# Will this change to a Trainium2 kernel pass its check?

The kernel runs 3 model parts in a row (fnetb, mingru, cerebras) on the 8 cores of one Trainium2 chip. It is written with Tile and Bass and kept as a source tree under src/, which a build step joins into one file. The check builds it, runs it in the instruction-level simulator with the race detector on, and compares the outputs with a reference. The source before the change passes.

## The change

~~~diff
--- a/src/common/ready.py
+++ b/src/common/ready.py
@@ -1,3 +1,4 @@
+from concourse import mybir
 from src.common import ring
 def warm(core, n, i=7):
     ident, out = core.mem["ident"][:], ring.take(core, i)[:, 0:128]
@@ -6,6 +7,10 @@
 def spare(core):
     core.dve.by(core.DVE.memset(core.mem["spare"][:], 0.0))
     core.holds(core.dve, core.mem["spare"])
+def preload_pool(core):
+    c, t = core, core.mem["hello"][:, 0:8]
+    c.pool.by(c.POOL.tensor_tensor(t, t, t, op=mybir.AluOpType.mult))
+    c.holds(c.pool, core.mem["hello"])
 def preload(core, function):
     c, spare = core, core.mem["spare"]
     c.act.by(c.ACT.activation(spare[:, 1:2], spare[:, 0:1], function))
--- a/src/schedule.py
+++ b/src/schedule.py
@@ -7,7 +7,7 @@
 from src.common.core import Core
 from src.common.flip import flip
 from src.common.held import Late, Places
-from src.common.ready import preload, spare, warm
+from src.common.ready import preload, preload_pool, spare, warm
 from src.common.tick import wait, waits
 from src.fnetb import angles, columns, config as fnetb, down, finish, tables, tokens, up
 from src.mingru import carry, config as mingru, gates, out, scan, sides, trail, up as gated
@@ -94,6 +94,7 @@
     c.keys.flip("dd")
     ready = sums.share(c, 1, mem["xt1"], flipped)
     send_rows(c, 0)
+    preload_pool(c)
     c.holds(c.dve, mem["keep"])
     c.holds(c.act, mem["keep"])
     preload(c, F.Sigmoid)
@@ -109,7 +110,6 @@
     received = carry.receive(c)
     c.keys.flip("aaaa")
     counts = trail.trail(c, carry.combine(c, received), prepared)
-    warm(c, 10)
     c.stream.pump()
     product = lambda s: out.product(c, s, "go", 6, lambda f: (c.dve, counts[s, f]), "out_bias")
     sums.send(c, 2, product(1))
~~~

## Review

The change adds a Pool multiply in place on the tile "hello" and removes one warm call. Where in src/ is "hello" named, and where is it placed?

~~~text
$ grep -rnE hello src
src/common/consts.py:5:    "ident32": ("const", 0, (128, 128), F32), "ident": ("const", 512, (128, 128), BF), "ones": ("const", 1984, (1, 128), BF), "hello": ("const", 2240, (16, 16), BF),
src/common/exchange.py:26:        self.hello = tick("hello")
src/common/exchange.py:77:        c, t = self.core, self.core.mem["hello"]
src/common/exchange.py:81:        send = lambda arm, rank: self.transfer(arm, rank ^ 1, self.hello, t[:, 8:16], t[:, 0:8])
src/common/exchange.py:83:            c.POOL.wait_ge(self.hello.sem, 16)
~~~

The grep named "hello" as a const tile at offset 2240, shape 16 by 16 in BF, and as a tick in src/common/exchange.py, used at lines 77 to 83. Who writes and sends the tile there, into which columns, and what does Pool wait for?

~~~text
$ cat -n src/common/exchange.py | sed -n '1,80p'
1	from concourse.libnrt import PhysicalAddress
2	from concourse.replica_groups import get_dma_mask_from_physical, logical_to_physical_core_id
3	from src.common.tick import Tick, wait
4	ARMS = 128
5	def route(arm, rank):
6	    there = PhysicalAddress.from_phys(logical_to_physical_core_id(arm.logical - arm.logical % 8 + rank))
7	    return dict(pid=there.pnc, routing_id=there.rid, dma_engine_mask=get_dma_mask_from_physical(arm.pa.phys, there.phys))
8	def engines(to):
9	    return bin(to["dma_engine_mask"]).count("1")
10	def share_out(arm, rank):
11	    to, narrow = route(arm, rank), min(route(arm, r)["dma_engine_mask"] for r in range(8))
12	    if to["dma_engine_mask"] != narrow:
13	        to["dma_engine_mask"] &= ~narrow
14	    assert engines(to) == 8, to
15	    return to
16	class Links:
17	    def __init__(self, core):
18	        tick = lambda name: Tick(core.tc, name, fresh=True)
19	        self.core = core
20	        self.sent, self.lent, self.cast, self.read = (tick(n) for n in ("sent", "lent", "cast", "read"))
21	        self.pair, self.shared = ([tick(f"{n}{e}") for e in range(4)] for n in ("pair", "shared"))
22	        self.ends, self.mix, self.x = (tick(n) for n in ("ends_in", "mix_in", "x_in"))
23	        self.hidden = [tick(f"hidden_in{n}") for n in range(4)]
24	        self.rows, self.stats, self.slices = (tick(n) for n in ("rows_in", "stats_in", "slices_in"))
25	        self.calm = tick("calm")
26	        self.hello = tick("hello")
27	        self.root = [tick(f"root{i}") for i in range(3)]
28	        self.reads = dict.fromkeys(range(8), 0)
29	        self.waited = dict.fromkeys(range(8), 0)
30	    def to_pair(self, arrived, read, theirs, mine):
31	        c = self.core
32	        for arm in c.POOL.switch_core_id(n=ARMS):
33	            c.POOL.remote_dma(theirs, mine, arrived.sem, read.sem, **route(arm, arm.logical % 8 ^ 1))
34	        arrived.arrives(16)
35	        read.arrives(16)
36	        return c.pool.by(c.POOL.nop())
37	    def gather(self, arrived, theirs, mine, settle=True, pattern="R p f -> S p R f"):
38	        c, G = self.core, self.core.POOL
39	        G.remote_dma_broadcast_einops(theirs, mine, arrived.sem, self.cast.sem, repeat=pattern)
40	        self.cast.arrives(G.remote_dma_broadcast_local_sem_inc)
41	        arrived.arrives(16)
42	        if settle:
43	            wait(G, *self.cast.now)
44	        c.pool.by(G.nop())
45	    def arms(self, send, landed=None):
46	        c, after = self.core, dict(self.reads)
47	        for arm in c.POOL.switch_core_id(n=ARMS):
48	            rank = arm.logical % 8
49	            after[rank] = self.reads[rank] + send(arm, rank)
50	            if landed:
51	                if after[rank] > self.waited[rank]:
52	                    c.POOL.wait_ge(self.read.sem, after[rank])
53	                landed(rank)
54	        self.reads = after
55	        if landed:
56	            self.waited = dict(after)
57	        return c.pool.by(c.POOL.nop())
58	    def transfer(self, arm, rank, arrived, theirs, mine, by=route):
59	        to = by(arm, rank)
60	        self.core.POOL.remote_dma(theirs, mine, arrived.sem, self.read.sem, **to)
61	        return engines(to)
62	    def fan_out(self, arrived, theirs, mine, await_=()):
63	        G, transfer = self.core.POOL, self.transfer
64	        def send(arm, rank):
65	            return sum(transfer(arm, r, arrived, theirs, mine(r), share_out) for r in range(8)) if rank == 0 else 0
66	        def landed(rank):
67	            for tick in await_:
68	                G.wait_ge(tick.sem, 8)
69	        return self.arms(send, landed if await_ else None)
70	    def calm_down(self):
71	        self.arms(lambda arm, rank: 0, lambda rank: self.core.POOL.nop().then_inc(self.calm.sem, 1) if rank else None)
72	    def to_root(self, i, theirs, mine):
73	        G, arrived = self.core.POOL, self.root[i]
74	        send = lambda arm, rank: self.transfer(arm, 0, arrived, theirs(rank), mine)
75	        return self.arms(send, lambda rank: G.wait_ge(arrived.sem, 96) if rank == 0 else None)
76	    def greet(self, after):
77	        c, t = self.core, self.core.mem["hello"]
78	        v = c.dve.by(c.DVE.memset(t[:, 0:8], 0.0))
79	        wait(c.POOL, c.dve, v)
80	        wait(c.POOL, *after)
~~~

Line 78 has DVE zero columns 0 to 8 of "hello", and line 79 has Pool wait for it; line 81 sends that slice to columns 8 to 16 of the pair core. Does greet wait for its own send to be read before it ends?

~~~text
$ cat -n src/common/exchange.py | sed -n '76,140p'
76	    def greet(self, after):
77	        c, t = self.core, self.core.mem["hello"]
78	        v = c.dve.by(c.DVE.memset(t[:, 0:8], 0.0))
79	        wait(c.POOL, c.dve, v)
80	        wait(c.POOL, *after)
81	        send = lambda arm, rank: self.transfer(arm, rank ^ 1, self.hello, t[:, 8:16], t[:, 0:8])
82	        def landed(rank):
83	            c.POOL.wait_ge(self.hello.sem, 16)
84	            if rank == 0:
85	                c.POOL.nop().then_inc(self.calm.sem, 1)
86	        self.arms(send, landed)
87	        c.marks["calm"] = (self.calm, self.calm.arrives(1))
88	        c.holds(c.dve, t)
89	        c.holds(c.pool, t)
~~~

In the schedule, where the change adds a call right after send_rows(c, 0) and removes warm(c, 10), where does greet stand?

~~~text
$ cat -n src/schedule.py | sed -n '1,75p'
1	from concourse import mybir
2	from src import plan
3	from src.cerebras import config as cerebras, dense, finish as last, heads, intake, mix, out as output, prepare, scores, weights, widen
4	from src.cerebras.keys import BANKS, Keys
5	from src.common import consts, norm, sums
6	from src.common.arena import BF
7	from src.common.core import Core
8	from src.common.flip import flip
9	from src.common.held import Late, Places
10	from src.common.ready import preload, spare, warm
11	from src.common.tick import wait, waits
12	from src.fnetb import angles, columns, config as fnetb, down, finish, tables, tokens, up
13	from src.mingru import carry, config as mingru, gates, out, scan, sides, trail, up as gated
14	F = mybir.ActivationFunctionType
15	def run(tc, ins, outs):
16	    c = Core(tc, ins, outs)
17	    plan.place(c)
18	    plan.stream(c)
19	    c.turned, c.keys, c.pairs, c.scanned = [], Keys(c), 0, [0, 0]
20	    c.parts = [[c.nc.dram_tensor(f"gather{i}{n}", [256, 768], BF) for n in range(4)] for i in (0, 1)]
21	    c.third = c.nc.dram_tensor("gather2", [128, 1536], BF)
22	    with c.section("all layers"):
23	        fnet_layer(c)
24	        gates_part(c)
25	        gated_part(c)
26	        attention(c, hand_over(c))
27	        dense_part(c)
28	    stores = [(outs[i][256 * n : 256 * n + 256, :], part[:, :]) for i, parts in enumerate(c.parts) for n, part in enumerate(parts)]
29	    for some in (stores[:1], stores[1:7], stores[7:], [(outs[2][:, :], c.third[:, :])]):
30	        store(c, some)
31	def store(c, pairs):
32	    for arm in c.tc.SwitchCoreId([mybir.EngineType.SP], n=128):
33	        if arm.logical % 8 == 0:
34	            for out, source in pairs:
35	                c.SP.dma_start(out=out, in_=source, max_dma_last_dim=1536)
36	def send_rows(c, i):
37	    v = c.links.to_root(i, lambda r: c.parts[i][r // 2][128 * (r % 2) : 128 * (r % 2) + 128, :], c.mem["keep"][:])
38	    c.rows_sent = (c.pool, v)
39	    c.holds(c.pool, c.mem["keep"], *c.parts[i])
40	def fnet_layer(c):
41	    consts.load(c)
42	    tables.load(c)
43	    c.stream.pump()
44	    consts.build(c)
45	    c.places = Places(c.DVE, c.DVE.partition_id())
46	    c.late = Late(c.POOL, c.POOL.partition_id())
47	    warm(c, 36)
48	    c.links.greet(c.table[1].now)
49	    spare(c)
50	    angles.turn(c, 0)
51	    angles.turn(c, 1)
52	    for k in range(8):
53	        if k + 2 < 8:
54	            angles.turn(c, k + 2)
55	        tokens.add(c, k)
56	    ready = tokens.evacuate(c)
57	    sums.send(c, 0, columns.product(c, 1, ready))
58	    columns.product(c, 0, ready)
59	    c.columns.build(0)
60	    preload(c, F.Gelu_apprx_tanh)
61	    summed = sums.receive(c, 0)
62	    c.stream.pump()
63	    xt = c.mem["xt0"]
64	    ready = turn_over(c, 0, summed, fnetb.EPS, True, xt, fnetb.GAIN, fnetb.BIAS, idle=16)
65	    hid = up.up(c, xt, ready, lambda: (tables.spread_rows(c), prepare.build(c)))
66	    c.stream.pump()
67	    sums.send(c, 1, down.product(c, 1, xt, hid[1]))
68	    c.columns.build(1)
69	    gates.biases(c)
70	    down.product(c, 0, xt, hid[0])
71	def turn_over(c, e, ready, eps, centred, xt, gain, bias=None, keep=None, idle=0):
72	    pieces = norm.halves(c)
73	    v = norm.stats(c, pieces, eps, centred, ready, keep)
74	    warm(c, idle)
75	    if centred:
~~~

Lines 86 to 89 of src/common/exchange.py showed greet ending in arms and holds, and lines 47 to 49 of src/schedule.py put greet after warm and before spare. What stands on Pool around the added multiply, and what surrounds the removed warm?

~~~text
$ cat -n src/schedule.py | sed -n '71,150p'
71	def turn_over(c, e, ready, eps, centred, xt, gain, bias=None, keep=None, idle=0):
72	    pieces = norm.halves(c)
73	    v = norm.stats(c, pieces, eps, centred, ready, keep)
74	    warm(c, idle)
75	    if centred:
76	        d, a = norm.scale(c, pieces, centred, v)
77	        flipped = flip(c, xt, [(c.dve, d), (c.act, a)], c.mem["rows"], c.mem["ident"], gain, bias)
78	    else:
79	        flipped = flip(c, xt, [(c.dve, norm.diagonal(c, v)), (c.act, c.kept)], keep, c.mem["diag"], gain)
80	    warm(c, 12)
81	    return sums.share(c, e, xt, flipped)
82	def gates_part(c):
83	    mem = c.mem
84	    summed = sums.receive(c, 1)
85	    c.stream.pump()
86	    c.keys.flip("aaaa")
87	    v = norm.stats(c, norm.halves(c), fnetb.EPS, True, summed)
88	    kept = finish.rows(c, v)
89	    c.keys.flip("aaaa")
90	    v = finish.mean_square(c, kept, mingru.EPS)
91	    c.keys.flip("a")
92	    warm(c, 28)
93	    flipped = flip(c, mem["xt1"], [(c.dve, norm.diagonal(c, v))], mem["keep"], mem["diag"], mingru.GAIN)
94	    c.keys.flip("dd")
95	    ready = sums.share(c, 1, mem["xt1"], flipped)
96	    send_rows(c, 0)
97	    c.holds(c.dve, mem["keep"])
98	    c.holds(c.act, mem["keep"])
99	    preload(c, F.Sigmoid)
100	    gates.forget_and_feed(c, mem["xt1"], 0, ready[0])
101	    begun = sides.begin(c, mem["xt1"])
102	    gates.forget_and_feed(c, mem["xt1"], 1, ready[1])
103	    joined = carry.join(c, scan.ends(c))
104	    sided = sides.end(c, mem["xt1"], begun)
105	    carry.exchange(c, joined)
106	    c.stream.pump()
107	    prepared = trail.prepare(c, sided)
108	    c.keys.flip("aaaaaa")
109	    received = carry.receive(c)
110	    c.keys.flip("aaaa")
111	    counts = trail.trail(c, carry.combine(c, received), prepared)
112	    warm(c, 10)
113	    c.stream.pump()
114	    product = lambda s: out.product(c, s, "go", 6, lambda f: (c.dve, counts[s, f]), "out_bias")
115	    sums.send(c, 2, product(1))
116	    product(0)
117	def gated_part(c):
118	    mem = c.mem
119	    c.keys.flip("adadadada")
120	    summed = sums.receive(c, 2)
121	    c.stream.pump()
122	    wait(c.ACT, *c.rows_sent)
123	    ready = turn_over(c, 2, summed, mingru.EPS, False, mem["xt0"], mingru.MLP_GAIN, keep=mem["keep"], idle=24)
124	    counts = gated.up(c, mem["xt0"], ready)
125	    c.stream.pump()
126	    product = lambda s: out.product(c, s, "md", 8, lambda f: (c.dve, counts[f // 2, s]))
127	    sums.send(c, 3, product(1))
128	    product(0)
129	    c.keys.flip("adadad")
130	def hand_over(c):
131	    summed = sums.receive(c, 3)
132	    a, d = sums.copy(c, 0, c.mem["keep"], [n for _, n in summed])
133	    wait(c.POOL, *c.links.cast.now)
134	    wait(c.POOL, c.act, a)
135	    wait(c.POOL, c.dve, d)
136	    keep = c.mem["keep"]
137	    c.stream.pump()
138	    of = lambda t, r: t[64 * (r % 2) : 64 * (r % 2) + 64]
139	    c.links.fan_out(c.links.rows, c.mem["row_in"][:], lambda r: of(keep[:], r))
140	    counted = norm.stats(c, [keep[:, 0:384], keep[:, 384:768]], cerebras.EPS, True, [(c.act, a), (c.dve, d)])
141	    wait(c.POOL, c.dve, counted)
142	    stat = c.mem["stat"][:, 0:4]
143	    v = c.links.fan_out(c.links.stats, c.mem["stat_in"][:, 0:4], lambda r: of(stat, r), (c.links.rows, c.links.stats))
144	    c.sliced = c.links.fan_out(c.links.slices, c.mem["x_slice"][:], lambda r: keep[:, 192 * (r % 4) : 192 * (r % 4) + 192], (c.links.slices,))
145	    c.holds(c.pool, *c.names("keep", "row_in", "x_slice", "stat", "stat_in"))
146	    c.holds(c.dve, keep)
147	    return v
148	def attention(c, arrived):
149	    mem = c.mem
150	    send_rows(c, 1)
~~~

In src/common/ready.py, what do warm, spare and preload write, and through which slots does warm go?

~~~text
$ cat -n src/common/ready.py | sed -n '1,30p'
1	from src.common import ring
2	def warm(core, n, i=7):
3	    ident, out = core.mem["ident"][:], ring.take(core, i)[:, 0:128]
4	    for _ in range(n):
5	        core.PE.matmul(out, lhsT=ident, rhs=ident, start=True, stop=True)
6	def spare(core):
7	    core.dve.by(core.DVE.memset(core.mem["spare"][:], 0.0))
8	    core.holds(core.dve, core.mem["spare"])
9	def preload(core, function):
10	    c, spare = core, core.mem["spare"]
11	    c.act.by(c.ACT.activation(spare[:, 1:2], spare[:, 0:1], function))
12	    c.holds(c.act, spare)
~~~

In src/common/tick.py, what does by attach to an instruction, which the new multiply would also carry on Pool, and how is a wait made?

~~~text
$ cat -n src/common/tick.py | sed -n '1,40p'
1	class Tick:
2	    def __init__(self, tc, name, fresh=False):
3	        self.sem = tc.alloc_semaphore(name, fresh=fresh)
4	        self.name, self.n, self.base, self.seen = name, 0, 0, {}
5	    def by(self, ins, k=1):
6	        ins.then_inc(self.sem, k)
7	        self.n += k
8	        return self.n
9	    def arrives(self, k):
10	        self.n += k
11	        return self.n
12	    @property
13	    def now(self):
14	        return self, self.n
15	def wait(eng, tick, value):
16	    if value > max(tick.base, tick.seen.get(id(eng), 0)):
17	        eng.wait_ge(tick.sem, value - tick.base)
18	        tick.seen[id(eng)] = value
19	def waits(eng, pairs):
20	    for tick, value in pairs:
21	        wait(eng, tick, value)
~~~

Beyond the text of warm in src/common/ready.py, its slots come from ring.take. In src/common/ring.py, what does take wait for and release, so that the removal of the warm with ten matmuls can be weighed?

~~~text
$ cat -n src/common/ring.py | sed -n '1,60p'
1	from src.common.tick import waits
2	def take(core, i):
3	    waits(core.PE, core.evacuated[i])
4	    return core.bank[i]
5	def done(core, i, tick):
6	    core.evacuated[i] = [tick.now]
7	    core.holds(tick, core.bank[i])
~~~

Ring.take waits PE on core.evacuated, and Tick.by adds one to c.pool. Hazards named: the greet read of columns 0 to 8, c.pool counts, and PE waits or bank 7 data lost with warm. In src/mingru/trail.py, what are the Pool and DVE steps and the counts they give?

~~~text
$ cat -n src/mingru/trail.py | sed -n '1,50p'
1	from concourse import mybir
2	from src.common.tick import wait
3	A = mybir.AluOpType
4	POOLED = 4
5	def prepare(core, sided):
6	    c, mem, counts = core, core.mem, []
7	    for eng, tick, chunks in ((c.DVE, c.dve, range(POOLED)), (c.POOL, c.pool, range(POOLED, 6))):
8	        wait(eng, c.act, sided)
9	        for f in chunks:
10	            for name in ("product", "state"):
11	                t = mem[name][:, f, :]
12	                ins = eng.tensor_tensor(t, t, mem["side"][:, f, :], op=A.mult)
13	        counts.append(tick.by(ins))
14	        c.holds(tick, *c.names("product", "state", "side"))
15	    return counts
16	def trail(core, carried, prepared):
17	    c, mem, V = core, core.mem, core.DVE
18	    wait(V, c.dve, max(carried, prepared[0]))
19	    counts = {}
20	    for s in (1, 0):
21	        at = slice(128 * s, 128 * s + 128)
22	        for f in range(6):
23	            if f == POOLED:
24	                wait(V, c.pool, prepared[1])
25	            ins = V.scalar_tensor_tensor(mem["hidden"][:, f, at], mem["product"][:, f, at], mem["carry"][:, s, f : f + 1], mem["state"][:, f, at], op0=A.mult, op1=A.add)
26	            counts[s, f] = c.dve.by(ins)
27	    c.holds(c.dve, *c.names("product", "state", "carry", "hidden"))
28	    c.free["values, second half"] = [c.dve.now]
29	    return counts
~~~

In src/common/sums.py, which waits stand before PE writes banks 2 and 3 in product(1), and what does Pool do in share, send and receive?

~~~text
$ cat -n src/common/sums.py | sed -n '1,70p'
1	from src.common.tick import wait
2	def product(core, s, terms):
3	    c, counts = core, []
4	    for h in (0, 1):
5	        for i, (lhsT, rhs, ready) in enumerate(terms):
6	            if ready:
7	                wait(c.PE, *ready)
8	            ins = c.PE.matmul(c.bank[2 * s + h][:, 0:384], lhsT=lhsT, rhs=rhs(h), start=i == 0, stop=i == len(terms) - 1)
9	        counts.append(c.pe.by(ins))
10	    c.holds(c.pe, c.bank[2 * s], c.bank[2 * s + 1])
11	    return counts
12	def copy(core, s, out, counts):
13	    c = core
14	    wait(c.ACT, c.pe, counts[0])
15	    a = c.act.by(c.ACT.copy(out[:, 0:384], c.bank[2 * s][:, 0:384]))
16	    wait(c.DVE, c.pe, counts[1])
17	    d = c.dve.by(c.DVE.tensor_copy(out[:, 384:768], c.bank[2 * s + 1][:, 0:384]))
18	    c.holds(c.act, out, c.bank[2 * s])
19	    c.holds(c.dve, out, c.bank[2 * s + 1])
20	    return a, d
21	def send(core, e, counts):
22	    c, out, into = core, core.mem["send"], core.mem[f"recv{e}"]
23	    for eng in (c.ACT, c.DVE):
24	        wait(eng, *c.links.sent.now)
25	    a, d = copy(c, 1, out, counts)
26	    wait(c.POOL, c.act, a)
27	    wait(c.POOL, c.dve, d)
28	    c.links.to_pair(c.links.pair[e], c.links.sent, into[:], out[:])
29	    c.holds(c.pool, into, out)
30	def receive(core, e):
31	    c, counts, came = core, [], core.mem[f"recv{e}"]
32	    wait(c.PE, *c.links.pair[e].now)
33	    for h in (0, 1):
34	        ins = c.PE.matmul(c.bank[h][:, 0:384], lhsT=c.mem["ident"][:], rhs=came[:, 384 * h : 384 * h + 384], start=False, stop=True, skip_group_check=True)
35	        counts.append((c.pe, c.pe.by(ins)))
36	    c.holds(c.pe, came, c.mem["ident"], c.bank[0], c.bank[1])
37	    return counts
38	def share(core, e, xt, ready):
39	    c = core
40	    for tick, n in ready:
41	        wait(c.POOL, tick, n)
42	    c.links.to_pair(c.links.shared[e], c.links.lent, xt[:, 1], xt[:, 0])
43	    c.holds(c.pool, xt)
44	    return [ready, [c.links.shared[e].now]]
~~~

In src/mingru/out.py, which PE waits stand ahead of the first matmul of the output product, now that warm no longer precedes it?

~~~text
$ cat -n src/mingru/out.py | sed -n '1,40p'
1	from src.common import sums
2	def product(core, s, name, chunks, ready, bias=None):
3	    c, mem = core, core.mem
4	    w = c.stream.use(*(f"{name}{k}" for k in range(chunks // 2)))
5	    at, terms = slice(128 * s, 128 * s + 128), []
6	    for f in range(chunks):
7	        terms.append((mem["hidden"][:, f, at], lambda h, f=f: w[f // 2][:, f % 2, 384 * h : 384 * h + 384], ready(f)))
8	    if s == 0:
9	        terms.append((mem["ident"][:], lambda h: mem["keep"][:, 384 * h : 384 * h + 384], None))
10	        if bias:
11	            terms.append((mem["ones"][:], lambda h: mem[bias][:, 384 * h : 384 * h + 384], c.last.now))
12	    counts = sums.product(c, s, terms)
13	    c.holds(c.pe, mem["hidden"])
14	    if s == 0:
15	        c.stream.free(*(f"{name}{k}" for k in range(chunks // 2)))
16	        c.holds(c.pe, *c.names("ident", "keep"), *(c.names(bias, "ones") if bias else ()))
17	    return counts
~~~

In src/cerebras/keys.py, which banks do the flips between the gates and the output product take, and which engine evacuates each?

~~~text
$ cat -n src/cerebras/keys.py | sed -n '1,60p'
1	from src.common import ring
2	from src.common.tick import wait
3	BANKS = 48
4	class Keys:
5	    def __init__(self, core):
6	        self.core, self.n = core, 0
7	    def flip(self, engines):
8	        c = self.core
9	        out = c.mem["flipped_keys"][:]
10	        for letter in engines:
11	            i, part = divmod(self.n, 3)
12	            w, at = c.stream.use(f"key{i}"), 4 + self.n % 4
13	            bank = ring.take(c, at)
14	            for s in range(4):
15	                to = bank[:].rearrange("p (f s n) -> p s f n", f=4, s=4)[:, s]
16	                ins = c.PE.matmul(to, lhsT=w[:, part, 128 * s : 128 * s + 128], rhs=c.mem["ident"][:].rearrange("p (f n) -> p f n", f=4), start=True, stop=True)
17	            v = c.pe.by(ins)
18	            c.holds(c.pe, bank, c.mem["ident"], c.stream.by_name[f"key{i}"].tensor)
19	            if part == 2:
20	                c.stream.free(f"key{i}")
21	            eng, tick = (c.ACT, c.act) if letter == "a" else (c.DVE, c.dve)
22	            wait(eng, c.pe, v)
23	            piece = out[:, 4 * self.n : 4 * self.n + 4, :].rearrange("p f s -> p (f s)")
24	            tick.by(eng.copy(piece, bank[:]) if letter == "a" else eng.tensor_copy(piece, bank[:]))
25	            ring.done(c, at, tick)
26	            c.holds(tick, c.mem["flipped_keys"])
27	            self.n += 1
~~~

The flips take bank 4 + n%4 and the last one in bank 7 is n=19, evacuated by ACT; trail gives dve counts that out.product waits for. The increments of one remote_dma stay unread. Does the changed kernel pass?

## Verdict

1. The change adds one Pool in-place multiply on columns 0 to 8 of "hello" after send_rows, and removes warm(c, 10) on PE.
2. Write before multiply: greet lines 78 and 79 have Pool wait for the DVE memset. The value is zero, so 0 times 0 gives no NaN.
3. Send read against the overwrite, the heaviest risk: greet passes landed to arms, whose lines 51 and 52 wait on read.sem for the engines counted. to_root takes the same path with the summed count before the multiply. The count one remote_dma adds was not read; likely it matches. The partner writes columns 8 to 16, which the multiply leaves alone.
4. Counts: by raises sem and n together, and the c.pool waits that were read use returned values. In-order completion of Pool was not read; likely it holds.
5. Removed warm: it waited for bank 7 and added no tick. key flip n=23 uses bank 4 + 3 = 7 and its own take waits for the ACT copy of n=19. product waits for DVE counts of trail. Earlier ACT copies of banks 1 to 3 are likely covered by the flips' takes.
6. The multiply waits for nothing new, so no cycle appears; trail.py line 12 uses the same instruction form on Pool.

Forecast: passes.

## The check

~~~text
tile_stack_fnetb_mingru_cerebras.py: 51 modules, 1709 lines
Relative error of output 0 in the simulator: 3.646e-03
Relative error of output 1 in the simulator: 6.453e-03
Relative error of output 2 in the simulator: 7.492e-03
1 passed
~~~

## What the pass rests on

The check printed 1 passed, so the forecast held. The wait chosen is PE's take of bank 7 in the flip after the removed warm. Which keys.flip calls in src/ fix its number?

~~~text
$ grep -rnE 'keys\.flip\(|\.free\[|keys\.n\b' src
src/schedule.py:86:    c.keys.flip("aaaa")
src/schedule.py:89:    c.keys.flip("aaaa")
src/schedule.py:91:    c.keys.flip("a")
src/schedule.py:94:    c.keys.flip("dd")
src/schedule.py:109:    c.keys.flip("aaaaaa")
src/schedule.py:111:    c.keys.flip("aaaa")
src/schedule.py:119:    c.keys.flip("adadadada")
src/schedule.py:129:    c.keys.flip("adadad")
src/schedule.py:152:    c.keys.flip("aaaaaaadadad")
src/schedule.py:153:    assert c.keys.n == BANKS
src/common/stream.py:58:        self.placed += self.fly(row[3], row[1], row[2], c.free[row[4]])
src/fnetb/tokens.py:29:    c.free["values, first half"] = [c.pe.now]
src/mingru/trail.py:28:    c.free["values, second half"] = [c.dve.now]
src/cerebras/scores.py:7:    assert keys.n == BANKS
~~~

Which lines of src/ have PE wait directly, so that a second wait on ACT between flips 19 and 23 would show?

~~~text
$ grep -rnE 'waits?\((c|core|self\.core)\.PE\b|PE\.wait_ge' src
src/schedule.py:167:    waits(c.PE, {tick.name: (tick, n) for tick, n in c.stream.placed}.values())
src/common/sums.py:7:                wait(c.PE, *ready)
src/common/sums.py:32:    wait(c.PE, *c.links.pair[e].now)
src/common/flip.py:13:    waits(c.PE, ready)
src/common/stream.py:86:        waits(self.core.PE, last.values())
src/common/consts.py:17:    wait(c.PE, c.dve, v)
src/common/columns.py:30:        wait(c.PE, *tick.now)
src/common/ring.py:3:    waits(core.PE, core.evacuated[i])
src/fnetb/down.py:5:    wait(c.PE, *c.spread)
src/fnetb/down.py:11:            wait(c.PE, *ready[f // 4])
src/fnetb/down.py:16:            wait(c.PE, *c.early.now)
src/fnetb/tokens.py:6:    wait(c.PE, *c.table[2 + k // 2].now)
src/fnetb/tokens.py:7:    wait(c.PE, *c.turned[k])
src/fnetb/angles.py:4:    wait(c.PE, *c.table[k // 4].now)
src/fnetb/angles.py:6:        wait(c.PE, *c.turned[k - 4])
src/fnetb/tables.py:26:    wait(c.PE, *c.early.now)
src/fnetb/columns.py:6:    waits(c.PE, ready)
src/fnetb/up.py:13:        waits(c.PE, ready[slot])
src/mingru/gates.py:19:    waits(c.PE, ready)
src/mingru/up.py:12:        waits(c.PE, ready[slot])
src/mingru/carry.py:19:    wait(c.PE, c.dve, v)
src/mingru/carry.py:35:    wait(c.PE, c.pool, c.pool.by(c.POOL.tensor_copy(mem["picked"][:], steps)))
src/cerebras/mix.py:4:    wait(c.PE, c.dve, spread)
src/cerebras/mix.py:5:    wait(c.PE, c.act, valued)
src/cerebras/mix.py:12:        wait(c.PE, c.dve, ready[half])
src/cerebras/intake.py:15:    wait(c.PE, c.dve, counts[0])
src/cerebras/intake.py:16:    wait(c.PE, c.act, counts[1])
src/cerebras/widen.py:23:        wait(c.PE, *ready[j])
src/cerebras/dense.py:10:    waits(c.PE, ready)
src/cerebras/dense.py:32:    wait(c.PE, *c.last.now)
src/cerebras/dense.py:35:        wait(c.PE, *c.links.hidden[n].now)
src/cerebras/weights.py:9:    wait(c.PE, c.dve, scored)
src/cerebras/weights.py:36:    wait(c.PE, c.dve, d)
src/cerebras/weights.py:37:    wait(c.PE, c.act, a)
src/cerebras/scores.py:8:    wait(c.PE, c.act, q)
src/cerebras/scores.py:10:        waits(c.PE, c.evacuated[i])
src/cerebras/scores.py:27:    wait(c.PE, c.dve, multiplied)
src/cerebras/heads.py:11:    waits(c.PE, ready)
src/cerebras/heads.py:35:    wait(c.PE, *c.last.now)
src/cerebras/out.py:7:    wait(c.PE, c.pool, c.sliced)
(41 lines in all)
~~~

The flip strings give 4+4+1+2=11, then 6 and 4, so 21 flips stand before line 119; n=19 is an ACT copy and n=23 takes 4 + 23%4 = bank 7 again. The PE list shows no direct ACT wait in trail or product. Does the race detector object when take is skipped at n=23?

With warm(c, 10) gone from src/schedule.py, the next PE wait for the ACT copy of flip n=19 out of bank 7 is ring.take at flip n=23 in src/cerebras/keys.py. Before the change the warm matmuls took bank 7 and made that wait. Without the take at n=23, PE knows of ACT only up to the copy of n=18, so its matmuls may overwrite bank 7 while the ACT copy of n=19 still reads it. The race detector should report a RaceCondition between that copy and the PE write.

~~~diff
--- a/src/cerebras/keys.py
+++ b/src/cerebras/keys.py
@@ -10,7 +10,7 @@
         for letter in engines:
             i, part = divmod(self.n, 3)
             w, at = c.stream.use(f"key{i}"), 4 + self.n % 4
-            bank = ring.take(c, at)
+            bank = c.bank[at] if self.n == 23 else ring.take(c, at)
             for s in range(4):
                 to = bank[:].rearrange("p (f s n) -> p s f n", f=4, s=4)[:, s]
                 ins = c.PE.matmul(to, lhsT=w[:, part, 128 * s : 128 * s + 128], rhs=c.mem["ident"][:].rearrange("p (f n) -> p f n", f=4), start=True, stop=True)
~~~

The kernel should build, and the run should stop with a PsumBankConflict on bank 7: PE matmul write of flip n=23 in src/cerebras/keys.py against the ACT copy of flip n=19.

~~~text
tile_stack_fnetb_mingru_cerebras.py: 51 modules, 1709 lines
E   concourse.bass_interp.WorkerRaceCondition: Worker process crashed during simulation: 1 (exit code 1), 2 (exit code 1), 3 (exit code 1), 4 (exit code 1), 5 (exit code 1), 6 (exit code 1)
E   Worker 1 raised bass_rust.PsumBankConflict: PSUM bank conflict (core 0): PE WRITE(bank7) and the earlier Activation READ(bank7) both use PSUM bank 7, partitions 0-31, and nothing orders them: the earlier instruction is Activation instruction #96 and engine PE is only synchronized with Activation instructions through #95. Two engines may not access one 2048-byte PSUM bank within the same 32-partition quadrant at the same time, reads included and whether or not their bytes overlap (here partitions 0-127 on Activation and 0-127 on PE): the bank is one single-ported RAM per partition and the hardware does not arbitrate. On trn2 the NEFF runs to completion and NRT reports TRAINIUM_NC_ERROR_TYPE_PSUM_COLLISION (NRT_EXEC_COMPLETED_WITH_ERR, code 1004), a colliding read can return corrupted data and a colliding Activation or DVE write is mostly dropped; measured for every pairing of a PE write, an Activation read or write and a DVE read or write in one block, clean across quadrants and across banks. Order the two with a semaphore wait, or put them on different banks. (neuron-cc's schedul
E   Prior Instruction I-3625 : ACT TensorCopy wait:S[pe]>=70 out=[dt.bfloat16@timed_kernel/flipped_keys_149_set+9728:[[24576, 128], [1, 512]]] in=[dt.float32@bank7_set:[[512, 128], [1, 512]]]  update:S[act]++1 layer=timed_kernel
E   Current Instruction I-4026 :  PE Matmult out=[dt.float32@bank7_set:[[512, 128], [128, 4], [1, 32]]] in=[dt.bfloat16@timed_kernel/ident_95_set:[[128, 128], [1, 128]], dt.bfloat16@timed_kernel/key7_3508_set+1024:[[1536, 128], [1, 128]]] start_tensor_calc=True stop_tensor_calc=True tile_size=(128, 128) tile_position=(0, 0)  layer=timed_kernel
E   Prior READ AP: PhysicalAccessPattern(ap=[[512, 128], [1, 512]], offset=0, dtype=dt.float32, dynamic_ap_info=None, memref='bank7', memsetref='bank7_set', shape_register=None, bass_ap=None)
E   Current WRITE AP: PhysicalAccessPattern(ap=[[512, 128], [128, 4], [1, 32]], offset=0, dtype=dt.float32, dynamic_ap_info=None, memref='bank7', memsetref='bank7_set', shape_register=None, bass_ap=None)
E   Prior Instruction Traceback:
E     File "test_sim_stack_fnetb_mingru_cerebras.py", line 1161, in test_tile_stack_fnetb_mingru_cerebras
E       _rtest()
E     File "test_sim_stack_fnetb_mingru_cerebras.py", line 867, in test_tile_stack_fnetb_mingru_cerebras
E       _ret = tile_stack_fnetb_mingru_cerebras_kernel(tc, ins, outs)
E     File "src/main.py:17, in tile_stack_fnetb_mingru_cerebras_kernel
E       schedule__run(tc, ins, outs)
E     File "src/schedule.py:24, in schedule__run
E       schedule__gates_part(c)
E     File "src/schedule.py:111, in schedule__gates_part
E       c.keys.flip("aaaa")
E     File "src/cerebras/keys.py:24, in flip
E       tick.by(eng.copy(piece, bank[:]) if letter == "a" else eng.tensor_copy(piece, bank[:]))
E   Current Instruction Traceback:
E     File "test_sim_stack_fnetb_mingru_cerebras.py", line 1161, in test_tile_stack_fnetb_mingru_cerebras
E       _rtest()
E     File "test_sim_stack_fnetb_mingru_cerebras.py", line 867, in test_tile_stack_fnetb_mingru_cerebras
E       _ret = tile_stack_fnetb_mingru_cerebras_kernel(tc, ins, outs)
E     File "src/main.py:17, in tile_stack_fnetb_mingru_cerebras_kernel
E       schedule__run(tc, ins, outs)
E     File "src/schedule.py:25, in schedule__run
E       schedule__gated_part(c)
E     File "src/schedule.py:119, in schedule__gated_part
E       c.keys.flip("adadadada")
E     File "src/cerebras/keys.py:16, in flip
E       ins = c.PE.matmul(to, lhsT=w[:, part, 128 * s : 128 * s + 128], rhs=c.mem["ident"][:].rearrange("p (f n) -> p f n", f=4), start=True, stop=True)
E   (The other workers' errors are in this exception's `raised`, and on stderr.)
1 failed
~~~

## Why

With `warm(c, 10)` gone from `src/schedule.py`, bank 7 stays ordered because flip n=23 in `src/cerebras/keys.py` calls `ring.take`, which makes PE wait on semaphore `act` for the ACT copy of flip n=19 before its matmuls rewrite the bank. The second run bears this out: with that one take skipped, Worker 1 raised PsumBankConflict on bank 7, PE being synchronized with ACT only through instruction #95 while the copy was #96. The runs do not isolate the added Pool multiply on `hello`; the change left the waits in `greet` and `arms` as they were.

Here PE's reuse of bank 7 at flip n=23 held where a take after the n=19 copy waited for it, that of `warm` before the change and the flip's own after it, and failed with neither.

Read before the verdict: src/common/exchange.py:1-80, src/common/exchange.py:76-140, src/schedule.py:1-75, src/schedule.py:71-150, src/common/ready.py:1-30, src/common/tick.py:1-40, src/common/ring.py:1-60, src/mingru/trail.py:1-50, src/common/sums.py:1-70, src/mingru/out.py:1-40, src/cerebras/keys.py:1-60.
